# Will this change to a Trainium2 kernel pass its check?

The kernel runs 3 model parts in a row (pythia1b, helium, granmoe) on the 8 cores of one Trainium2 chip. It is written with Tile and Bass and kept as a source tree under src/, which a build step joins into one file. The check builds it, runs it in the instruction-level simulator with the race detector on, and compares the outputs with a reference. The source before the change passes.

## The change

~~~diff
--- a/src/schedule.py
+++ b/src/schedule.py
@@ -74,8 +74,11 @@
     with Section(k) as s:
         down.tiles(k, s, LATE, EVEN)
     k.x.scatter_parts(p.recv[LATE][0][:], p.part[LATE][0][:])
+    values = granmoe_load.cache(k, "v")
     with Section(k) as s:
-        down.tiles(k, s, LATE, ODD)
+        wait(k.nc.sync, down.tiles(k, s, LATE, ODD[:4]))
+        k.stream.run(s, values[:2])
+        down.tiles(k, s, LATE, ODD[4:])
     k.x.scatter_parts(p.recv[LATE][1][:], p.part[LATE][1][:])
 def late_exchange(k):
     p = k.py
@@ -84,19 +87,19 @@
         wait(k.nc.vector, k.mark["hid", EARLY, 0])
         fold.tile_on_dve(k, s, LATE, 0)
         up.tiles(k, s, EARLY, (1, 2))
-        up.tiles(k, s, EARLY, (3,))
+        wait(k.nc.sync, (k.pe, k.pe.n))
+        k.stream.run(s, granmoe_load.cache(k, "v")[2:])
+        up.tiles(k, s, EARLY, (3, 4, 5))
         fold.tile_on_dve(k, s, LATE, 1)
-        up.tiles(k, s, EARLY, (4,))
     for j in range(2):
         k.x.gather_tiles(p.y[j][:], p.own[LATE][j][:])
 def helium(k):
     nc, p = k.nc, k.py
     with Section(k) as s:
-        last = [(f, *up.product(k, s, EARLY, f)) for f in (5, 6, 7)]
-        for one in last[:2]:
-            up.finish(k, s, EARLY, *one)
+        last = [(f, *up.product(k, s, EARLY, f)) for f in (6, 7)]
+        up.finish(k, s, EARLY, *last[0])
         gains = helium_norm.gains(k, s, 0)
-        up.finish(k, s, EARLY, *last[2])
+        up.finish(k, s, EARLY, *last[1])
         odd_weights(k, s, gains[0], last[-1][-1])
         gains += helium_norm.gains(k, s, 1)
         nc.scalar.preload_act_table(ACT.Sqrt)
@@ -111,8 +114,6 @@
     rows.send(k, p.late_rows, p.rows[LATE])
     with Section(k) as s:
         down.tiles(k, s, EARLY, EVEN)
-    k.x.scatter_parts(p.recv[EARLY][0][:], p.part[EARLY][0][:])
-    with Section(k) as s:
         helium_down.tiles(k, s, range(8))
     k.x.scatter_parts(k.he.recv[0][:], k.he.part[0][:])
     with Section(k) as s:
@@ -127,13 +128,15 @@
         wait(engine, up_done)
     k.stream.run(s, helium_load.down(k) + granmoe_load.output(k))
     wait(k.nc.sync, keys.pad(k, s))
-    k.stream.run(s, granmoe_load.cache(k, "k") + granmoe_load.projections(k) + granmoe_load.cache(k, "v"))
+    k.stream.run(s, granmoe_load.cache(k, "k") + granmoe_load.projections(k))
 def granmoe(k):
     p, he = k.py, k.he
     with Section(k) as s:
         down.tiles(k, s, EARLY, ODD[:1])
+        warm.fill(k, s, 10)
         helium_fold.tile(k, s, 0)
     k.x.send(k.gr.y1[:], he.own[0][:, LAST], repeat="R p t -> S p R t")
+    k.x.scatter_parts(p.recv[EARLY][0][:], p.part[EARLY][0][:])
     k.x.scatter_parts(he.recv[1][:], he.part[1][:])
     with Section(k) as s:
         k.nc.scalar.preload_act_table(ACT.Sqrt)
~~~

## Review

The change moves the granmoe "v" cache loads, the scatter of EARLY part 0 and several up tiles in src/schedule.py. This look is to find out how the sections, marks and exchanges stand in the first part of that file before the change.

~~~text
$ cat -n src/schedule.py | sed -n '1,80p'
1	from src.common import rows, setup, warm
2	from src.common.exchange import Exchange
3	from src.common.kernel import Kernel
4	from src.common.names import ACT, ENG
5	from src.common.order import Section, wait
6	from src.granmoe import keys, load as granmoe_load, mix as granmoe_mix, norm as granmoe_norm, output, project as granmoe_project
7	from src.granmoe import rotation, scores as granmoe_scores
8	from src.granmoe.plan import Plan as GranmoePlan
9	from src.helium import down as helium_down, fold as helium_fold, gate, load as helium_load, norm as helium_norm
10	from src.helium.config import LAST
11	from src.helium.plan import Plan as HeliumPlan
12	from src.pythia1b import down, fold, load, mix, norm, project, scores, tables, up
13	from src.pythia1b.config import EARLY, LATE
14	from src.pythia1b.plan import Plan as PythiaPlan
15	EVEN, ODD = range(0, 16, 2), range(1, 16, 2)
16	def run(tc, ins, outs):
17	    k = Kernel(tc, ins, outs)
18	    setup.place(k)
19	    k.py, k.he, k.gr = PythiaPlan(k), HeliumPlan(k), GranmoePlan(k)
20	    targets = [*k.py.recv[LATE], *k.py.recv[EARLY], *k.py.y, k.gr.y1, *k.he.recv, k.gr.recv, k.he.rows, *k.py.rows[EARLY]]
21	    with tc.manual_schedule():
22	        setup.early(k)
23	        first_loads(k)
24	        k.x = Exchange(k, [t[:] for t in targets] + [k.py.late_rows[:, :, :, :]], 17)
25	        first_rows(k)
26	        attention_and_late_rows(k)
27	        late_exchange(k)
28	        helium(k)
29	        granmoe(k)
30	        ends(k)
31	        k.x.close()
32	    k.arena.close()
33	def first_loads(k):
34	    with Section(k) as s:
35	        load.rows(k, s)
36	        k.nc.scalar.preload_act_table(ACT.Sqrt)
37	        k.stream.batch(s, k.small[5], load.angles(k) + granmoe_load.angles(k), k.nc.scalar)
38	        k.stream.batch(s, k.small[0], k.vectors[0].loads(), k.nc.sync)
39	        k.stream.batch(s, k.small[1], k.vectors[1].loads(), k.nc.sync)
40	        wait(k.nc.gpsimd, k.mark["x", 2])
41	        s.frees(k.pool.up(k.nc.gpsimd.memset(k.py.seen[:], 0.0)), k.py.seen)
42	def first_rows(k):
43	    load.own_columns(k)
44	    with Section(k) as s:
45	        for name, marks in zip(("w_k", "w_q", "w_v"), (k.stream.run(s, w) for w in load.projections(k))):
46	            for i, mark in enumerate(marks):
47	                k.mark[name, i] = mark
48	        k.stream.run(s, load.weights(k))
49	        vectors, more = norm.emit(k, s)
50	        project.emit(k, s, vectors, more)
51	def attention_and_late_rows(k):
52	    p = k.py
53	    with Section(k) as s:
54	        k.stream.run(s, helium_load.gate_up(k, 0))
55	        rest = scores.emit(k, s)
56	        up.tiles(k, s, LATE, (0,))
57	        project.turn_values(k, s)
58	        for one in rest:
59	            scores.divide(k, s, *one)
60	        up.tiles(k, s, LATE, (1, 2))
61	        mix.turn(k, s, LATE)
62	        up.tiles(k, s, LATE, (3,))
63	        mix.values(k, s, LATE)
64	        up.tiles(k, s, LATE, (4,))
65	        mix.turn(k, s, EARLY)
66	        up.tiles(k, s, LATE, (5,))
67	        mix.values(k, s, EARLY)
68	        up.tiles(k, s, LATE, (6, 7))
69	        s.frees(k.mark["scores"], p.q, p.k)
70	    with Section(k) as s:
71	        tables.residual(k, s)
72	        rotation.spread(k, s)
73	    rotation.emit(k)
74	    with Section(k) as s:
75	        down.tiles(k, s, LATE, EVEN)
76	    k.x.scatter_parts(p.recv[LATE][0][:], p.part[LATE][0][:])
77	    with Section(k) as s:
78	        down.tiles(k, s, LATE, ODD)
79	    k.x.scatter_parts(p.recv[LATE][1][:], p.part[LATE][1][:])
80	def late_exchange(k):
~~~

The diff shows that the "v" loads stood last, after keys.pad and the projections. This look is to find out how Section, wait and the marks order instructions in src/common/order.py.

~~~text
$ cat -n src/common/order.py | sed -n '1,57p'
1	class Count:
2	    def __init__(self, tc, name):
3	        self.name, self.sem = name, tc.alloc_semaphore(name)
4	        self.n = 0
5	        self.entry = 0
6	        self.seen = {}
7	    def up(self, inst, after=None, by=1):
8	        if after is not None and after[1] > after[0].entry:
9	            inst.wait_op(after[0].sem, after[1] - after[0].entry, "sem-ge")
10	        inst.then_inc(self.sem, by)
11	        self.n += by
12	        return self, self.n
13	def flat(marks):
14	    for mark in marks:
15	        if isinstance(mark, list):
16	            yield from flat(mark)
17	        elif mark is not None:
18	            yield mark
19	def wait(engine, *marks):
20	    for mark in flat(marks):
21	        count, value = mark
22	        if value > count.entry and value > count.seen.get(engine, 0):
23	            engine.wait_ge(count.sem, value - count.entry)
24	            count.seen[engine] = value
25	class Section:
26	    def __init__(self, k):
27	        self.k, self.done, self.last, self.constants = k, {}, {}, {}
28	    def __enter__(self):
29	        for count in self.k.counts:
30	            count.entry = count.n
31	            count.seen = {}
32	        self.guard = self.k.tc.tile_critical(done=self.done)
33	        self.guard.__enter__()
34	        self.banks = {}
35	        self.k.section = self
36	        return self
37	    def frees(self, mark, *tensors):
38	        count, value = mark
39	        assert value > count.entry, "a mark from before this section"
40	        for t in tensors:
41	            before = self.last.get((t.name, count.name))
42	            self.last[t.name, count.name] = (count, max(value, before[1] if before else 0), t)
43	    def __exit__(self, *exc):
44	        if exc[0] is None:
45	            for bank in self.banks.values():
46	                for mark in flat([bank.free]):
47	                    if mark[1] > mark[0].entry:
48	                        self.frees(mark, bank.tensor)
49	            for count, value, t in self.last.values():
50	                self.done.setdefault((count.sem, value - count.entry), []).append(t[:])
51	            for count in self.k.counts:
52	                if count.n > count.entry:
53	                    self.done.setdefault((count.sem, count.n - count.entry), [])
54	            if self.done:
55	                self.done[next(iter(self.done))].extend(t[:] for t in self.constants.values())
56	            self.k.section = None
57	        return self.guard.__exit__(*exc)
~~~

order.py lines 7 to 24 skip a wait whose mark lies at or below the entry count, and lines 49 to 53 hand counts and tensors to tile_critical. This look is to find out which queue and count src/common/stream.py gives each load and what it waits for.

~~~text
$ cat -n src/common/stream.py | sed -n '1,23p'
1	from src.common.order import Count, wait
2	LANES = 8
3	class Stream:
4	    def __init__(self, k):
5	        self.nc = k.nc
6	        self.lanes = [Count(k.tc, f"lane{i}") for i in range(LANES)]
7	        self.last = [None] * LANES
8	        self.turn = 0
9	    def load(self, s, tensor, dst, src, queue=None):
10	        i = self.turn % LANES
11	        self.turn += 1
12	        queue = queue or self.nc.sync
13	        wait(queue, self.last[i])
14	        self.last[i] = self.lanes[i].up(queue.dma_start(out=dst, in_=src), by=16)
15	        s.frees(self.last[i], tensor)
16	        return self.last[i]
17	    def batch(self, s, count, loads, queue):
18	        for _, dst, src in loads:
19	            mark = count.up(queue.dma_start(out=dst, in_=src), by=16)
20	        s.frees(mark, *(tensor for tensor, _, _ in loads))
21	        return mark
22	    def run(self, s, loads):
23	        return [self.load(s, tensor, dst, src) for tensor, dst, src in loads]
~~~

The code of stream.py itself adds no wait for an earlier use of a load's destination: its one wait is on the previous load of the same lane, out of eight, and run uses nc.sync. This look is to find out which tensors granmoe_load.cache fills and how many entries the "v" list has.

~~~text
$ cat -n src/granmoe/load.py | sed -n '1,18p'
1	from src.common.names import P
2	from src.granmoe.config import TILES
3	def tiles(ap):
4	    return ap.rearrange("(k p) n -> p k n", p=P)
5	def angles(k):
6	    t = k.gr.angle_row
7	    return [(t, t[:, 32 * i:32 * i + 32], k.ins[name][0:1, :]) for i, name in enumerate(("granmoe_cos", "granmoe_sin"))]
8	def projections(k):
9	    p = k.gr
10	    return [(p.w_q, p.w_q[:], tiles(k.ins["granmoe_w_q"][:, :])),
11	            (p.w_kv, p.w_kv[:, :, 0:64], tiles(k.ins["granmoe_w_k"][:, :])),
12	            (p.w_kv, p.w_kv[:, :, 64:128], tiles(k.ins["granmoe_w_v"][:, :]))]
13	def cache(k, which):
14	    tensors = k.gr.keys if which == "k" else k.gr.v
15	    src = k.ins[f"granmoe_{which}_past"]
16	    return [(tensors[j], tensors[j][0:n], src[:, 0, P * j:P * j + n, :].rearrange("b p e -> p b e")) for j, n in TILES]
17	def output(k):
18	    return [(k.gr.w_o, k.gr.w_o[:], k.ins["granmoe_w_o"][:, :])]
~~~

The "v" list has one load for each pair in TILES and writes the first n partitions of k.gr.v[j], while the "k" list writes k.gr.keys. This look is to find out where src/granmoe/plan.py places v.

~~~text
$ cat -n src/granmoe/plan.py | sed -n '1,30p'
1	from src.common.names import BF, F32, P
2	from src.granmoe.config import K, KEYS, PAIRS, ROWS
3	class Plan:
4	    def __init__(self, k):
5	        a = k.arena.place
6	        self.w_q = a("tail", 0, "g_w_q", [P, K, P], BF, (0, 10))
7	        self.w_kv = a("tail", 2048, "g_w_kv", [P, K, P], BF, (0, 10))
8	        self.rot = a("tail", 4096, "g_rot", [P, 3, P], BF, (0, 10))
9	        self.sel = a("small", 384, "g_sel", [P, 2, P], BF, (0, 6))
10	        self.swp = a("small", 896, "g_swp", [P, 2, P], BF, (0, 6))
11	        self.angles = a("tail", 4864, "g_angles", [P, 64], BF, (5, 6))
12	        self.angle_row = a("tail", 4992, "g_angle_row", [1, 64], BF, (0, 6))
13	        self.w_o = a("mlp", 36864, "g_w_o", [P, 1024], BF, (8, 10))
14	        self.keys = [a("hm", 3072 * j, f"g_keys{j}", [P, 24, 64], BF, (8, 9)) for j in range(3)]
15	        self.v = [a("att", 5376 + 3072 * j, f"g_v{j}", [P, 24, 64], BF, (5, 10)) for j in range(3)]
16	        self.kt = a("early", 0, "g_kt", [P, PAIRS, KEYS], BF, (9, 10))
17	        self.y1 = a("small", 0, "g_y1", [P, K, ROWS], BF, (0, 11))
18	        self.sq = a("early", 14720, "g_sq", [P, K, ROWS], BF, (10, 10))
19	        self.h = a("early", 15104, "g_h", [P, K, ROWS], BF, (10, 10))
20	        self.root = a("early", 15488, "g_root", [P, ROWS], F32, (10, 10))
21	        self.qkv = a("early", 15584, "g_qkv", [P, 2, ROWS], BF, (10, 10))
22	        self.qb = a("early", 15680, "g_qb", [P, PAIRS * 52], BF, (10, 10))
23	        self.vn = a("early", 16928, "g_vn", [ROWS, 64], BF, (10, 10))
24	        self.p = a("early", 17056, "g_p", [48, KEYS], BF, (10, 10))
25	        self.pt = a("early", 17728, "g_pt", [P, 3, 48], BF, (10, 10))
26	        self.mix = a("early", 18016, "g_mix", [P, ROWS], BF, (10, 10))
27	        self.y2 = a("early", 18112, "g_y2", [P, K, ROWS], BF, (11, 11))
28	        self.rows = a("early", 18496, "g_rows", [ROWS, 1024], BF, (11, 11))
29	        self.soft = a("early", 20544, "g_soft", [48, 4], F32, (10, 10))
30	        self.recv = a("small", 3072, "g_recv", [P, 8, 192], BF, (0, 11))
~~~

plan.py line 15 places v[j] in region "att" at 5376 + 3072 * j with lifetime (5, 10), so three tiles span 9216 bytes there. This look is to find out what down.tiles in src/pythia1b/down.py returns and which tensors it frees.

~~~text
$ cat -n src/pythia1b/down.py | sed -n '1,20p'
1	from src.common import evacuate, matmul
2	from src.common.names import P
3	from src.pythia1b.config import FF_TILES, HALF, HEAD_TILES
4	def tile(k, s, half, d, engine):
5	    nc, p = k.nc, k.py
6	    bank = k.banks.next(s)
7	    cols = slice(d * P, (d + 1) * P)
8	    pairs = [(p.w_o[:, m, cols], p.mix[half][:, m, :]) for m in range(HEAD_TILES)]
9	    pairs += [(p.w_down[f // 2][:, f % 2, cols], p.hid[half][f][:]) for f in range(FF_TILES)]
10	    done = matmul.group(k, bank, bank.f[:, 0:HALF], pairs)
11	    there = evacuate.copy(k, engine or (nc.scalar if d // 2 % 2 else nc.vector), bank, done, p.part[half][d % 2][:, d // 2, :], bank.f[:, 0:HALF])
12	    s.frees(there, p.part[half][d % 2])
13	    k.mark["down"] = there
14	    return done
15	def tiles(k, s, half, which, engine=None):
16	    p = k.py
17	    for d in which:
18	        done = tile(k, s, half, d, engine)
19	    s.frees(done, p.w_o, *p.w_down, p.mix[half], *p.hid[half])
20	    return done
~~~

down.tiles returns the PE mark of its last matmul group, above the entry count, so the new wait on nc.sync in the LATE ODD section is a real one. This look is to find out on which semaphore src/common/exchange.py puts scatter_parts, send and gather_tiles, since the EARLY scatter now stands after the y1 send.

~~~text
$ cat -n src/common/exchange.py | sed -n '1,39p'
1	from concourse import bass
2	from concourse.replica_groups import get_cc_xor_peer_info
3	from src.common.names import CORES, ENG
4	ALL = [list(range(CORES))]
5	ARMS = 128
6	class Exchange:
7	    def __init__(self, k, targets, slots):
8	        self.k = k
9	        self.guard = k.tc.collective(replica_groups=ALL, shared_outs=targets, sems=slots)
10	        self.cc = self.guard.__enter__()
11	        self.slot = 0
12	    def close(self):
13	        self.guard.__exit__(None, None, None)
14	    def send(self, dst, src, **pattern):
15	        sem = self.cc.sems[self.slot]
16	        self.slot += 1
17	        inc = self.cc.remote_dma_broadcast_einops(dst, src, remote_sem=sem, **pattern)
18	        self.cc.wait_inc(sem, inc, acquire=[dst])
19	    def scatter_parts(self, dst, src):
20	        self.send(dst, src, rearrange="R p S t -> S p R t")
21	    def gather_tiles(self, dst, src):
22	        self.send(dst, src, repeat="R p t -> S p R t")
23	    def send_home(self, whole, pairs):
24	        sem = self.cc.sems[self.slot]
25	        self.slot += 1
26	        for arm in self.k.tc.SwitchCoreId([ENG.Pool], n=ARMS):
27	            rank = arm.logical % CORES
28	            if rank:
29	                peer = get_cc_xor_peer_info(arm.logical, rank)
30	                to = dict(rid=peer.peer_routing_id, pnc=peer.peer_pid, write_sem=sem.sem)
31	                pieces = [([bass.Src(src)], [bass.Dst(dst, **to)]) for dst, src in pairs(rank)]
32	                self.cc.remote_dma_fused([bass.RemoteDMATransfer(dma_engine_mask=peer.peer_dma_mask, pieces=pieces)])
33	            else:
34	                masks = (get_cc_xor_peer_info(arm.logical + r, r).peer_dma_mask for r in range(1, CORES))
35	                self.cc.wait_inc(sem, sum(mask.bit_count() for mask in masks), acquire=[whole])
36	    def at_home(self, *engines):
37	        for arm in self.k.tc.SwitchCoreId(engines, n=ARMS):
38	            if arm.logical % CORES == 0:
39	                yield
~~~

exchange.py lines 14 to 20 give each send its own slot semaphore and a wait_inc with acquire=[dst], and part is the source, so the EARLY source lives longer after the change. This look is to find out where part, recv, xc, hid, w_o and w_down lie in src/pythia1b/plan.py.

~~~text
$ cat -n src/pythia1b/plan.py | sed -n '1,53p'
1	from src.common.names import BF, F32, P
2	from src.pythia1b.config import FF_TILES, HALF, K, Q, ROWS
3	class Plan:
4	    def __init__(self, k):
5	        a = k.arena.place
6	        self.w_k = a("early", 0, "w_k", [P, K, 256], BF, (0, 2))
7	        self.w_q = a("early", 8192, "w_q", [P, K, 256], BF, (0, 2))
8	        self.w_v = a("early", 16384, "w_v", [P, K, 256], BF, (0, 2))
9	        self.x = [a("early", 24576 + 4096 * i, f"x{i}", [P, 2048], BF, (0, 1)) for i in range(3)]
10	        self.xt = a("early", 36864, "xt", [P, K, ROWS], BF, (1, 2))
11	        self.ha = a("early", 49152, "ha", [P, K, ROWS + 2], BF, (1, 2))
12	        self.hm = a("hm", 0, "hm", [P, K, ROWS + 2], BF, (1, 6))
13	        self.w_o = a("mlp", 0, "w_o", [P, 2, 2048], BF, (0, 10))
14	        self.w_up = [a("mlp", 8192 * (1 + i), f"w_up{i}", [P, 4, 1024], BF, (0, 6)) for i in range(4)]
15	        self.w_down = [a("mlp", 8192 * (5 + i), f"w_down{i}", [P, 2, 2048], BF, (0, 10)) for i in range(4)]
16	        self.stats = a("att", 14208, "stats", [P, 2, 4, 6], F32, (1, 2))
17	        self.sums = a("att", 14400, "sums", [P, 2], F32, (1, 2))
18	        self.junk = a("att", 5376, "junk", [P, 2048], BF, (1, 1))
19	        self.mv = a("att", 14496, "mv", [P, 2, 3], F32, (1, 2))
20	        self.var = a("att", 14528, "var", [P, 2, 2], F32, (1, 2))
21	        self.split = a("att", 14560, "split", [P, 2, 2, 3], BF, (1, 2))
22	        self.mean = a("part", 6144, "mean_bc", [P, ROWS], F32, (2, 8))
23	        self.root = a("part", 7680, "root_bc", [P, ROWS], F32, (2, 8))
24	        self.tmp = [a("part", 9216 + 1536 * i, f"tmp{i}", [P, ROWS], F32, (2, 2)) for i in range(2)]
25	        self.pre = [a("part", 9216 + 768 * i, f"pre{i}", [P, HALF], F32, (3, 8)) for i in range(4)]
26	        self.folded = a("const", 1632, "folded", [P, 14, 2], F32, (2, 6))
27	        self.up_bias = a("const", 1760, "up_bias", [P, FF_TILES, 2], F32, (2, 6))
28	        self.soft = a("const", 1536, "soft", [Q, 4, 4], F32, (3, 4))
29	        self.bias = a("const", 1600, "bias_od", [P, 2], F32, (0, 11))
30	        self.xc = a("att", 2304, "xc", [P, 3, 256], BF, (1, 6))
31	        self.angle_rows = a("att", 1536, "angle_rows", [Q, 2, P], BF, (0, 1))
32	        self.angles = a("part", 2048, "angles", [Q, 4, 4, 32], BF, (0, 2))
33	        self.xct = a("att", 0, "xct", [P, 2, ROWS], BF, (0, 11))
34	        self.cos = a("att", 3840, "cos", [64, ROWS], BF, (0, 2))
35	        self.sin = a("att", 4608, "sin", [64, ROWS], BF, (0, 2))
36	        self.k = a("att", 5376, "k", [P, 2, ROWS], BF, (2, 4))
37	        self.q = a("att", 6912, "q", [P, 2, ROWS], BF, (2, 4))
38	        self.v = a("att", 8448, "v", [P, 3, 256], BF, (2, 4))
39	        self.vt = a("part", 0, "vt", [P, 2, ROWS], BF, (2, 4))
40	        self.turn = a("att", 9984, "turn", [64, 2, ROWS], F32, (2, 2))
41	        self.p = [a("att", 9984 + 768 * i, f"p{i}", [Q, ROWS], BF, (3, 4)) for i in range(4)]
42	        self.pt = [a("att", 3840, "pt_early", [P, 2, HALF], BF, (4, 4)), a("att", 13056, "pt_late", [P, 3, HALF], BF, (4, 4))]
43	        self.mix = [a("att", 1536, "mix_early", [P, 2, HALF], BF, (4, 10)), a("att", 4608, "mix_late", [P, 2, HALF], BF, (4, 5))]
44	        self.hid = [[a("hid", 3072 * (1 - h) + 384 * f, f"hid{h}{f}", [P, HALF], BF, (4, 5) if h else (6, 10)) for f in range(FF_TILES)] for h in range(2)]
45	        self.part = [[a("part", 3072 * j, f"part{h}{j}", [P, 8, HALF], BF, (5, 6) if h else (9, 11)) for j in range(2)] for h in range(2)]
46	        self.recv = [None, [a("late", 3072 * j, f"recv1{j}", [P, 8, HALF], BF, (0, 6)) for j in range(2)]]
47	        self.recv[0] = [a(*at, f"recv0{j}", [P, 8, HALF], BF, life) for j, (at, life) in enumerate(((("att", 2304), (7, 11)), (("mlp", 24576), (10, 11))))]
48	        self.y = [a("late", 6144 + 3072 * j, f"y{j}", [P, 8, HALF], BF, (0, 10)) for j in range(2)]
49	        self.own = [[a("small", 6144 + 768 * (1 - h) + 384 * j, f"own{h}{j}", [P, HALF], BF, (5, 11)) for j in range(2)] for h in range(2)]
50	        self.seen = a("const", 1824, "seen", [1, 16], BF, (0, 1))
51	        self.acc = [a("early", 29824, "acc0", [P, 4, HALF], F32, (10, 10)), a("early", 56320, "acc1", [P, 4, HALF], F32, (6, 6))]
52	        self.rows = [[a("mlp", 16384 + 4096 * j, f"rows0{j}", [Q, 2, 8, P], BF, (10, 11)) for j in range(2)], a("small", 8448, "rows1", [Q, 2, 1, 256], BF, (6, 11))]
53	        self.late_rows = k.nc.dram_tensor("late_rows", [Q, 2, 8, 256], BF)
~~~

The occupants of att 5376 to 14592 other than g_v carry lifetimes ending by phase 4, and recv00 and mix_late sit below 5376 if HALF is 192, which is likely. EARLY part 0 now stays unsent while helium_down.tiles(range(8)) runs. This look is to find out where the part, recv, own and weight tiles of src/helium/plan.py lie.

~~~text
$ cat -n src/helium/plan.py | sed -n '1,22p'
1	from src.common.names import BF, F32, P
2	from src.helium.config import FF, ROWS, UNITS
3	class Plan:
4	    def __init__(self, k):
5	        a = k.arena.place
6	        self.w_gate = [a("early", 28160 * j, f"w_gate{j}", [P, 8, UNITS], BF, (3, 8)) for j in range(2)]
7	        self.w_up = [a("early", 28160 * j + 14080, f"h_w_up{j}", [P, 8, UNITS], BF, (3, 8)) for j in range(2)]
8	        self.w_down = [a("mlp", 8192 * (1 + i), f"h_w_down{i}", [P, 2, 2048], BF, (8, 9)) for i in range(3)]
9	        self.w_down.append(a("mlp", 32768, "h_w_down3", [P, 1, 2048], BF, (8, 9)))
10	        self.g = [a("early", 56320 + 768 * i, f"g{i}", [P, ROWS], F32, (8, 8)) for i in range(2)]
11	        self.u = [a("early", 57856 + 768 * i, f"u{i}", [P, ROWS], F32, (8, 8)) for i in range(2)]
12	        self.root = a("early", 59392, "root", [P, ROWS], F32, (8, 8))
13	        self.sq = [a("hm", 9216 + 1536 * i, f"sq{i}", [P, 4, ROWS], BF, (8, 8)) for i in range(2)]
14	        self.acc = [a("small", at, f"h_acc{i}", [P, 2, ROWS], F32, (8, 8)) for i, at in enumerate((9472, 1408))]
15	        self.sums = a("small", 11008, "h_sums", [P, ROWS], BF, (8, 8))
16	        self.seen = a("small", 9472, "h_seen", [1, 16], BF, (10, 10))
17	        self.h = [a("part", 3072 * j, f"h{j}", [P, 8, ROWS], BF, (8, 8)) for j in range(2)]
18	        self.hid = [a("hid", 384 * f, f"h_hid{f}", [P, ROWS], BF, (8, 9)) for f in range(len(FF))]
19	        self.part = [a("part", 6144 + 3072 * j, f"h_part{j}", [P, 8, ROWS], BF, (9, 10)) for j in range(2)]
20	        self.recv = [a("late", 3072 * j, f"h_recv{j}", [P, 8, ROWS], BF, (9, 11)) for j in range(2)]
21	        self.own = [a("small", 7680 + 384 * j, f"h_own{j}", [P, ROWS], BF, (10, 11)) for j in range(2)]
22	        self.rows = a("mlp", 8192, "h_rows", [96, 2, 2, 8, P], BF, (10, 11))
~~~

The placements show part0 at 0 to 6144 and h_part at 6144 to 12288 of "part", and hid of EARLY at 3072 to 6144 of "hid". Open hazards include bytes under g_v and the true end of its predecessors. schedule.py line 69 leaves the end of the p.q and p.k reads to the mark "scores". This look is to find out whether that mark covers the last read of q and k.

~~~text
$ cat -n src/pythia1b/scores.py | sed -n '1,29p'
1	from src.common import softmax
2	from src.common.order import wait
3	from src.pythia1b.config import HEAD_TILES, Q
4	def tile(k, s, i):
5	    nc, p = k.nc, k.py
6	    keys = 192 if i < 2 else 384
7	    bank = k.banks.next(s)
8	    out = bank.f[0:Q, 0:keys]
9	    wait(nc.tensor, bank.free)
10	    for m in range(HEAD_TILES):
11	        nc.tensor.matmul(out, lhsT=p.q[:, m, i * Q:(i + 1) * Q], rhs=p.k[:, m, 0:keys], start=m == 0, stop=False, skip_group_check=True)
12	    done = k.pe.up(nc.tensor.matmul(bank.f[0:Q, i * Q:keys], lhsT=k.use(k.ident)[0:Q, 0:Q], rhs=k.mask[:, 0:keys - i * Q], start=False, stop=True, skip_group_check=True))
13	    return bank, done, out, p.p[i][:, 0:keys], p.soft[:, i, :]
14	def powers(k, made):
15	    bank, done, out, p, soft = made
16	    return softmax.powers(k, bank, done, out, p, soft), p, soft
17	def divide(k, s, i, *powers_):
18	    k.mark["p", i] = there = softmax.divide(k, *powers_)
19	    s.frees(there, k.py.p[i], k.py.soft)
20	def emit(k, s):
21	    made = {i: tile(k, s, i) for i in (2, 3, 0, 1)}
22	    k.mark["scores"] = made[1][1]
23	    s.frees(made[1][1], k.mask)
24	    late = [(i, *powers(k, made[i])) for i in (2, 3)]
25	    early = []
26	    for i in range(2):
27	        divide(k, s, *late[i])
28	        early.append((i, *powers(k, made[i])))
29	    return early
~~~

The scores mark is the last matmul group of order 2, 3, 0, 1. This look is to find out whether the marks in src/pythia1b/mix.py cover the last reads of p, v and pt_late, all of which lie under g_v.

~~~text
$ cat -n src/pythia1b/mix.py | sed -n '1,31p'
1	from src.common import evacuate, matmul, transpose
2	from src.common.names import P
3	from src.pythia1b.config import HALF, HEAD_TILES, LATE, Q, key_tiles
4	def turn(k, s, half):
5	    nc, p = k.nc, k.py
6	    bank = k.banks.next(s)
7	    pairs = []
8	    for h in range(2):
9	        for j, n in key_tiles(half):
10	            at = (3 * h + j) * Q
11	            pairs.append((bank.b[0:n, at:at + Q], p.p[2 * half + h][:, P * j:P * j + n]))
12	    done = transpose.into(k, bank, pairs, Q, k.mark["p", 2 * half], k.mark["p", 2 * half + 1])
13	    src = bank.b[:, 0:6 * Q].rearrange("p (h j q) -> p j h q", h=2, j=3)
14	    dst = p.pt[half][:].rearrange("p j (h q) -> p j h q", h=2)
15	    if half == LATE:
16	        there = evacuate.copy(k, nc.vector, bank, done, dst, src)
17	    else:
18	        for j, n in key_tiles(half):
19	            there = evacuate.copy(k, nc.vector, bank, done, dst[0:n, j], src[0:n, j])
20	    s.frees(done, p.p[2 * half], p.p[2 * half + 1])
21	    k.mark["pt", half] = there
22	def values(k, s, half):
23	    nc, p = k.nc, k.py
24	    for m in range(HEAD_TILES):
25	        bank = k.banks.next(s)
26	        pairs = [(p.v[0:n, j, m * P:(m + 1) * P], p.pt[half][0:n, j, :]) for j, n in key_tiles(half)]
27	        done = matmul.group(k, bank, bank.f[:, 0:HALF], pairs, k.mark["pt", half], k.mark["values"])
28	        there = evacuate.copy(k, nc.scalar, bank, done, p.mix[half][:, m, :], bank.f[:, 0:HALF])
29	    k.mark["mix", half] = there
30	    s.frees(there, p.mix[half])
31	    s.frees(done, p.v, p.pt[half])
~~~

mix.py frees p, v and pt at PE marks after their last reads, so those predecessors of g_v are closed. This look is to find out the rows TILES loads, HALF, FF and whether k.pe is a Count.

~~~text
$ grep -rnE 'TILES =|HALF =|ROWS =|FF =|HALF,|self\.pe|Count\(|self\.counts|TILES\b.*= |KEYS =|KEYS, ' src
src/common/stream.py:6:        self.lanes = [Count(k.tc, f"lane{i}") for i in range(LANES)]
src/common/kernel.py:11:        self.pe, self.act, self.dve, self.pool = (Count(tc, n) for n in ("pe", "act", "dve", "pool"))
src/common/kernel.py:13:        self.small = [Count(tc, f"small{i}") for i in range(6)]
src/common/kernel.py:14:        self.counts = [self.pe, self.act, self.dve, self.pool, *self.small, *self.stream.lanes]
src/pythia1b/down.py:3:from src.pythia1b.config import FF_TILES, HALF, HEAD_TILES
src/pythia1b/mix.py:3:from src.pythia1b.config import HALF, HEAD_TILES, LATE, Q, key_tiles
src/pythia1b/config.py:2:HALF = 192
src/pythia1b/config.py:6:HEAD_TILES, FF_TILES = 2, 8
src/pythia1b/config.py:10:    return slice(half * HALF, half * HALF + HALF)
src/pythia1b/plan.py:2:from src.pythia1b.config import FF_TILES, HALF, K, Q, ROWS
src/pythia1b/fold.py:4:from src.pythia1b.config import HALF, columns
src/pythia1b/up.py:5:from src.pythia1b.config import HALF, K, LATE, columns
src/pythia1b/up.py:22:    m = norm.centre(k, bank, done, HALF, columns(half), pre, kept[:, 0:1], m, k.mark.get(("pre", f % 4)))
src/granmoe/mix.py:5:TILES = [(0, 128), (1, 128), (2, 65)]
src/granmoe/config.py:3:KEYS = 321
src/granmoe/config.py:4:TILES = [(0, 128), (1, 128), (2, 64)]
src/granmoe/plan.py:2:from src.granmoe.config import K, KEYS, PAIRS, ROWS
src/granmoe/scores.py:3:from src.granmoe.config import KEYS, PAIRS
src/helium/config.py:2:FF = [128] * 6 + [112]
~~~

granmoe/config.py line 4 gives 128, 128 and 64 rows, config.py line 2 gives HALF 192 and kernel.py line 11 makes k.pe a Count, so recv00 ends at 2304 + 8 * 192 * 2 = 5376, where g_v0 starts. The question now is whether the check confirms a pass; the gate code and the collective's library were not read.

## Verdict

1. The change loads g_v earlier, behind PE marks on nc.sync, regroups the EARLY up tiles, sends EARLY part 0 after y1 and adds warm matmuls.
2. Bytes of g_v (att 5376 to 14592): the other placements there end by phase 4. q and k end at the last scores group (scores.py 21 to 22, schedule.py 69); p, v and pt_late at mix.py 20 and 31. Section hands these counts and tensors to tile_critical (order.py 49 to 53). mix_late and recv00 end at 5376.
3. PE count: the marks of the new waits lie above the entry count, and the waits point to earlier PE work, so no cycle appears.
4. EARLY part 0 (part 0 to 3072) lives longer; h_part starts at 6144 and ODD tiles write part 1. hid0 and h_hid are disjoint.
5. The weightiest risk is the new order of remote sends. Each has its own slot, and its order likely matches on each core; y1 shares no placed bytes that were read. The collective's library and gate.py stay unread, so this is open but likely harmless.

Forecast: passes.

## The check

~~~text
tile_stack_pythia1b_helium_granmoe.py: 49 modules, 1521 lines
Relative error of output 0 in the simulator: 3.685e-03
Relative error of output 1 in the simulator: 4.546e-03
Relative error of output 2 in the simulator: 4.608e-03
1 passed
~~~

## What the pass rests on

The check passed, with relative errors up to 4.608e-03, so the open points did no harm. The first two g_v loads now stand inside the LATE ODD section, between two groups of PE reads of mix_late. The question is whether the separate bytes of mix_late and g_v0 are what keeps that safe.

The early g_v0 load starts after the PE mark of ODD[:4], while ODD[4:] still reads mix_late in the same section; stream.py makes the load wait for none of those reads. What keeps them apart is the placement of mix_late at 4608 to 5376, just below g_v0. Placed at 5376 instead, over the k tile whose reads end with the scores, mix_late would share bytes with g_v0, and the lifetimes (5, 5) and (6, 10) let the arena accept it. The load should then meet the matmuls of ODD[4:] with no wait between them, likely a data race.

~~~diff
--- a/src/granmoe/plan.py
+++ b/src/granmoe/plan.py
@@ -12,7 +12,7 @@
         self.angle_row = a("tail", 4992, "g_angle_row", [1, 64], BF, (0, 6))
         self.w_o = a("mlp", 36864, "g_w_o", [P, 1024], BF, (8, 10))
         self.keys = [a("hm", 3072 * j, f"g_keys{j}", [P, 24, 64], BF, (8, 9)) for j in range(3)]
-        self.v = [a("att", 5376 + 3072 * j, f"g_v{j}", [P, 24, 64], BF, (5, 10)) for j in range(3)]
+        self.v = [a("att", 5376 + 3072 * j, f"g_v{j}", [P, 24, 64], BF, (6, 10)) for j in range(3)]
         self.kt = a("early", 0, "g_kt", [P, PAIRS, KEYS], BF, (9, 10))
         self.y1 = a("small", 0, "g_y1", [P, K, ROWS], BF, (0, 11))
         self.sq = a("early", 14720, "g_sq", [P, K, ROWS], BF, (10, 10))
--- a/src/pythia1b/plan.py
+++ b/src/pythia1b/plan.py
@@ -40,7 +40,7 @@
         self.turn = a("att", 9984, "turn", [64, 2, ROWS], F32, (2, 2))
         self.p = [a("att", 9984 + 768 * i, f"p{i}", [Q, ROWS], BF, (3, 4)) for i in range(4)]
         self.pt = [a("att", 3840, "pt_early", [P, 2, HALF], BF, (4, 4)), a("att", 13056, "pt_late", [P, 3, HALF], BF, (4, 4))]
-        self.mix = [a("att", 1536, "mix_early", [P, 2, HALF], BF, (4, 10)), a("att", 4608, "mix_late", [P, 2, HALF], BF, (4, 5))]
+        self.mix = [a("att", 1536, "mix_early", [P, 2, HALF], BF, (4, 10)), a("att", 5376, "mix_late", [P, 2, HALF], BF, (5, 5))]
         self.hid = [[a("hid", 3072 * (1 - h) + 384 * f, f"hid{h}{f}", [P, HALF], BF, (4, 5) if h else (6, 10)) for f in range(FF_TILES)] for h in range(2)]
         self.part = [[a("part", 3072 * j, f"part{h}{j}", [P, 8, HALF], BF, (5, 6) if h else (9, 11)) for j in range(2)] for h in range(2)]
         self.recv = [None, [a("late", 3072 * j, f"recv1{j}", [P, 8, HALF], BF, (0, 6)) for j in range(2)]]
~~~

Data race: the race detector likely reports the sync DMA write of g_v0 against a PE read of mix_late in the LATE ODD section; a read of bytes last written through g_v0 is the second possibility.

~~~text
tile_stack_pythia1b_helium_granmoe.py: 49 modules, 1521 lines
E   concourse.bass_interp.WorkerRaceCondition: Worker process crashed during simulation: 1 (exit code 1), 2 (exit code 1), 3 (exit code 1), 4 (exit code 1), 5 (exit code 1), 6 (exit code 1), 7 (exit code 1), 8 (exit code 1)
E   Worker 1 raised bass_rust.RaceCondition: Single-core race (core 0)
E   WRITE(timed_kernel/g_v0_240) without proper synchronization with prior op READ(timed_kernel/mix_late_157) which is PE instruction #523, but this WRITE is only synchronized with PE instructions through #502. The current op is SDMA packets on HWDGE queue of SP (qSPDynamicHW) engines 0,1,2,3,4,5,6,7,8,9,10,11,12,13,14,15 (#37 on engine 0).
E   Prior Instruction I-1378 :  PE Matmult wait:S[dve]>=118 out=[dt.float32@bank2_set:[[512, 128], [1, 192]]] in=[dt.bfloat16@timed_kernel/mix_late_157_set:[[384, 128], [1, 192]], dt.bfloat16@timed_kernel/w_o_112_set+1664:[[4096, 128], [1, 128]]] start_tensor_calc=True stop_tensor_calc=False tile_size=(128, 128) tile_position=(0, 0)  layer=timed_kernel
E   Current Instruction I-1352 :  SP DMACopy wait:S[pe]>=51 out=[dt.bfloat16@timed_kernel/g_v0_240_set:[[1536, 128], [64, 24], [1, 64]]] in=[dt.bfloat16@granmoe_v_past_set:[[64, 128], [20480, 24], [1, 64]]] queue=qSPDynamicHW mode=Copy oob_is_err=True cce_op=AluOpType.bypass single_packet=False ant_dge_precooked=True  update:S[lane1]+=16 layer=timed_kernel
E   Prior READ AP: PhysicalAccessPattern(ap=[[384, 128], [1, 192]], offset=0, dtype=dt.bfloat16, dynamic_ap_info=None, memref='timed_kernel/mix_late_157', memsetref='timed_kernel/mix_late_157_set', shape_register=None, bass_ap=None)
E   Current WRITE AP: PhysicalAccessPattern(ap=[[1536, 128], [64, 24], [1, 64]], offset=0, dtype=dt.bfloat16, dynamic_ap_info=None, memref='timed_kernel/g_v0_240', memsetref='timed_kernel/g_v0_240_set', shape_register=None, bass_ap=None)
E   Shadow view of prior READ:506
E   Shadow view of current WRITE:988
E   Prior Instruction Traceback:
E     File "test_sim_stack_pythia1b_helium_granmoe.py", line 1161, in test_tile_stack_pythia1b_helium_granmoe
E       _rtest()
E     File "test_sim_stack_pythia1b_helium_granmoe.py", line 867, in test_tile_stack_pythia1b_helium_granmoe
E       _ret = tile_stack_pythia1b_helium_granmoe_kernel(tc, ins, outs)
E     File "src/main.py:15, in tile_stack_pythia1b_helium_granmoe_kernel
E       schedule__run(tc, ins, outs)
E     File "src/schedule.py:26, in schedule__run
E       schedule__attention_and_late_rows(k)
E     File "src/schedule.py:81, in schedule__attention_and_late_rows
E       pythia1b_down__tiles(k, s, pythia1b_config__LATE, schedule__ODD[4:])
E     File "src/pythia1b/down.py:18, in pythia1b_down__tiles
E       done = pythia1b_down__tile(k, s, half, d, engine)
E     File "src/pythia1b/down.py:10, in pythia1b_down__tile
E       done = common_matmul__group(k, bank, bank.f[:, 0:pythia1b_config__HALF], pairs)
E     File "src/common/matmul.py:7, in common_matmul__group
E       inst = nc.tensor.matmul(out, lhsT=left, rhs=right, start=i == 0, stop=i == last)
E   Current Instruction Traceback:
E     File "test_sim_stack_pythia1b_helium_granmoe.py", line 1161, in test_tile_stack_pythia1b_helium_granmoe
E       _rtest()
E     File "test_sim_stack_pythia1b_helium_granmoe.py", line 867, in test_tile_stack_pythia1b_helium_granmoe
E       _ret = tile_stack_pythia1b_helium_granmoe_kernel(tc, ins, outs)
E     File "src/main.py:15, in tile_stack_pythia1b_helium_granmoe_kernel
E       schedule__run(tc, ins, outs)
E     File "src/schedule.py:26, in schedule__run
E       schedule__attention_and_late_rows(k)
E     File "src/schedule.py:80, in schedule__attention_and_late_rows
E       k.stream.run(s, values[:2])
E     File "src/common/stream.py:23, in run
E       return [self.load(s, tensor, dst, src) for tensor, dst, src in loads]
E     File "src/common/stream.py:14, in load
E       self.last[i] = self.lanes[i].up(queue.dma_start(out=dst, in_=src), by=16)
E   caused by RuntimeError: in instruction I-1352: OpDebugInfo(OpDebugInfoData { op_name: None, tensorizer_id: None, filename: Some("tile_stack_pythia1b_helium_granmoe.py"), lineno: Some(187), bass_funcname: Some("common_stream__Stream.load"), kernel_name: Some("test_tile_stack_pythia1b_helium_granmoe:timed_kernel"), 
E   (The other workers' errors are in this exception's `raised`, and on stderr.)
1 failed
~~~

## Why

In src/pythia1b/plan.py mix_late fills att 4608 to 5376, and in src/granmoe/plan.py g_v0 starts at 5376. The changed LATE ODD section issues the g_v0 load on nc.sync behind the PE mark of ODD[:4], which leaves the mix_late reads of ODD[4:] uncovered; the load writes separate bytes, and the changed kernel passed. With mix_late placed at 5376 and the lifetimes fitted, the run ended in a RaceCondition: the g_v0 write was synchronized with PE through #502, the mix_late read was #523. The runs do not isolate the ends of g_v's earlier occupants, the later EARLY scatter, the regrouped up tiles or the warm matmuls. In these runs separate bytes for mix_late and g_v0 held, and shared bytes failed where the load's PE wait stopped short of a mix_late read.

Read before the verdict: src/schedule.py:1-80, src/common/order.py:1-57, src/common/stream.py:1-23, src/granmoe/load.py:1-18, src/granmoe/plan.py:1-30, src/pythia1b/down.py:1-20, src/common/exchange.py:1-39, src/pythia1b/plan.py:1-53, src/helium/plan.py:1-22, src/pythia1b/scores.py:1-29, src/pythia1b/mix.py:1-31.
